# Will this change to a Trainium2 kernel pass its check?

The kernel runs 4 model parts in a row (lintf, samvit, mingru, tinystar) on the 8 cores of one Trainium2 chip. It is written with Tile and Bass and kept as a source tree under src/, which a build step joins into one file. The check builds it, runs it in the instruction-level simulator with the race detector on, and compares the outputs with a reference. The source before the change passes.

## The change

~~~diff
--- a/src/common/stream.py
+++ b/src/common/stream.py
@@ -10,7 +10,7 @@
     def __init__(self, program):
         self.nc = program.nc
         self.ring = [program.tc.alloc_semaphore(f"load{i}") for i in range(RING)]
-        self.order, self.issued = [], 0
+        self.order, self.issued, self.parked = [], 0, {}
         self.begin()
     def begin(self):
         self.count, self.live, self.done, self.flying = [0] * RING, {}, [], []
@@ -23,6 +23,11 @@
             self.issue(batch)
             if batch.name == name:
                 return
+    def park(self, batches):
+        self.parked |= {b.name: b for b in batches}
+    def unpark(self, *names):
+        for name in names:
+            self.issue(self.parked.pop(name))
     def hold(self, mark):
         if mark is not None:
             self.nc.sync.wait_ge(mark.sem, mark.count)
--- a/src/lintf/mix.py
+++ b/src/lintf/mix.py
@@ -50,6 +50,7 @@
 def stage(p, k, states):
     q = queries(p, k)
     residual(p)
+    p.stream.unpark("s.hank")
     spin(p, 4, 5)
     state = summed(p, states)
     mT = ratio(p, q, state)
--- a/src/lintf/mlp.py
+++ b/src/lintf/mlp.py
@@ -25,6 +25,7 @@
 def stage(p, x1):
     t, bank = p.t, p.bank[RESIDUAL]
     p.act.engine.preload_act_table(FN.Gelu_apprx_tanh)
+    p.stream.unpark("s.vec", "s.rows")
     spin(p, 4, 6)
     h2 = norm(p, x1)
     p.stream.through("s.wv", after=h2[0])
--- a/src/mingru/loads.py
+++ b/src/mingru/loads.py
@@ -3,15 +3,15 @@
 from src.mingru import config as C
 def batches(p):
     i, t = (lambda n: p.ins["mingru_" + n]), p.t
-    plain = lambda name, src: Batch("m." + name, pieces(t("m." + name), i(src).rearrange("(k p) n -> p k n", p=128), 0, i(src).shape[0] // 128, 4))
-    split = lambda name, src: Batch("m." + name, pieces(t("m." + name), tiled(i(src)), 0, 4, 1))
+    plain = lambda name, src: [Batch(f"m.{name}{c}", pieces(t("m." + name), i(src).rearrange("(k p) n -> p k n", p=128), 4 * c, 4 * c + 4, 4)) for c in range(i(src).shape[0] // 512)]
+    split = lambda name, src: [Batch(f"m.{name}{c}", pieces(t("m." + name), tiled(i(src)), 2 * c, 2 * c + 2, 1)) for c in range(2)]
     w = lambda name, src: Batch("m." + name, [(t("m." + name), tiled(i(src)))])
     row = lambda n: i(n).rearrange("(a n) -> a n", a=1)
     small = Batch("m.vec", tall_loads([i("b_u"), i("b_f")], t("m.vec")) + [
         (t("m.rows"), row("b_o")),
         (t("m.ga"), row("g_a").to_broadcast([C.OWN, C.WIDTH])),
         (t("m.gm"), row("g_m").to_broadcast([C.ROWS, C.WIDTH])),
-    ])
-    own = [small, w("wf", "w_f"), w("wu", "w_u"), w("wy", "w_y"), plain("wo", "w_o")]
-    return own, [split("gate", "w_mgate"), split("up", "w_mup"), plain("down", "w_mdown")]
+    ], "scalar")
+    own = [w("wf", "w_f"), w("wu", "w_u"), w("wy", "w_y"), *plain("wo", "w_o")]
+    return [small], own, split("gate", "w_mgate"), split("up", "w_mup"), plain("down", "w_mdown")
 
--- a/src/mingru/mlp.py
+++ b/src/mingru/mlp.py
@@ -22,25 +22,25 @@
 def stage(p, trail):
     t, rows = p.t, C.ROWS
     steps = [(r, t("m.gT")[:, r, :]) for r in range(8)]
-    x1 = onto(p, turned_product(p, p.bank[2], t("m.wo"), steps, rows, 4, [trail.there, p.stream.mark("m.wo")]), 2)
+    x1 = onto(p, turned_product(p, p.bank[2], t("m.wo"), steps, rows, 4, [trail.there, p.stream.mark("m.wo0", "m.wo1")]), 2)
     spin(p, 1, 6)
     root = t("root")[:, 0:1]
     m = mean_square(p, residual(p), t("m.xn2"), t("root")[:, 1:2], root, C.EPS, x1)
     xn = p.dve.after(m).scalar_tensor_tensor(t("m.xn2"), residual(p), root[:rows, :], t("m.gm"), ALU.mult, ALU.mult)
     (m,) = turn(p, t("m.xn2"), (0,), (FOUR,), xn)
     h2 = p.dve.after(m).tensor_copy(t("m.h2T"), bf16(p.bank[0])[:, 0 : 4 * rows].rearrange("p (k r) -> p k r", k=4))
-    p.stream.through("t.wv", after=h2)
+    p.stream.through("t.down", after=h2)
     hid = []
     for c, (gb, ub) in enumerate(RING):
         for b, w in ((gb, t("m.gate")), (ub, t("m.up"))):
             for n in range(4):
                 j = 4 * c + n
-                m = chain(p, p.bank[b].ap[:, n * rows : n * rows + rows], [(w[:, k, j * 128 : j * 128 + 128], t("m.h2T")[:, k, :]) for k in range(4)], [h2, p.stream.mark("m.gate", "m.up"), p.bank[b].free])
+                m = chain(p, p.bank[b].ap[:, n * rows : n * rows + rows], [(w[:, k, j * 128 : j * 128 + 128], t("m.h2T")[:, k, :]) for k in range(4)], [h2, p.stream.mark("m.gate0", "m.gate1", "m.up0", "m.up1"), p.bank[b].free])
             if b == gb:
                 view = lambda bank: bank.ap[:, 0 : 4 * rows].rearrange("p (n r) -> p n r", n=4)
                 g = p.act.after(m).activation(t("m.sg")[:, 4 * c : 4 * c + 4, :], view(p.bank[gb]), FN.Silu)
         hid.append(p.dve.after(m, g).tensor_tensor(t("m.hid")[:, 4 * c : 4 * c + 4, :], view(p.bank[ub]), t("m.sg")[:, 4 * c : 4 * c + 4, :], ALU.mult))
-    steps = [(t("m.hid")[:, j, :], t("m.down")[:, j, :], hid[j // 4], p.stream.mark("m.down")) for j in range(12)]
+    steps = [(t("m.hid")[:, j, :], t("m.down")[:, j, :], hid[j // 4], p.stream.mark(f"m.down{j // 4}")) for j in range(12)]
     m = chain(p, residual(p), steps, xn, part="next")
     return p.dve.after(m).tensor_copy(t("m.y2"), residual(p))
 
--- a/src/samvit/loads.py
+++ b/src/samvit/loads.py
@@ -9,10 +9,12 @@
     halves = i("w_o").rearrange("(a k p) n -> a p k n", a=2, p=128)
     pick = lambda a: halves[bass.ds(a, 1), :, :, :].rearrange("a p k n -> (a p) k n")
     up, down = tiled(i("w_up")), tiled(i("w_down"))
+    small = [
+        Batch("s.hank", [(t("s.hank"), bass.AP(i("pos_bias").tensor, 384, [[1, 128], [1023, 6], [1, 128]]))], "scalar"),
+        Batch("s.vec", wide_loads([i(n) for n in C.WIDE], t("s.wide")) + tall_loads([i(n) for n in C.TALL], t("s.tall")) + wide_loads([i("b_up")], t("s.bias")), "scalar"),
+        Batch("s.rows", wide_loads([i(n) for n in C.ROWS], t("s.rows")), "scalar"),
+    ]
     first = [
-        Batch("s.vec", wide_loads([i(n) for n in C.WIDE], t("s.wide")) + tall_loads([i(n) for n in C.TALL], t("s.tall")) + wide_loads([i("b_up")], t("s.bias"))),
-        Batch("s.rows", wide_loads([i(n) for n in C.ROWS], t("s.rows"))),
-        Batch("s.hank", [(t("s.hank"), bass.AP(i("pos_bias").tensor, 384, [[1, 128], [1023, 6], [1, 128]]))]),
         w("wq", "w_q"),
         w("wk", "w_k"),
         w("wv", "w_v"),
@@ -20,7 +22,7 @@
         Batch("s.far", [(t("s.far"), pick(1 - half))]),
         *[Batch(f"s.up{c}", pieces(t("s.up"), up, 2 * c, 2 * c + 2, 1)) for c in range(3)],
     ]
-    return first, [
+    return small, first, [
         *[Batch(f"s.down{c}", pieces(t("s.down"), down, 6 * c, 6 * c + 6, 2)) for c in range(2)],
     ]
 
--- a/src/samvit/mlp.py
+++ b/src/samvit/mlp.py
@@ -41,10 +41,10 @@
 def stage(p, heads):
     t = p.t
     p.act.engine.preload_act_table(FN.Gelu_apprx_tanh)
+    p.stream.unpark("m.vec", "t.vec")
     x1 = projected(p, heads)
     spin(p, 4, 6)
     h2, xh = norm(p, x1)
-    p.stream.through("t.vec", after=h2[0])
     hid = up_gelu(p, t("s.hid"), t("s.h2T"), t("s.up"), t("s.cols"), C.BIAS_UP, (0, 1, 6, 7), h2, [p.stream.mark("s.up0", "s.up1", "s.up2")] * 3)
     for c, out in enumerate(halves(p, PARTIAL)):
         steps = [bias_row(p, t("s.half"), C.ROW_DOWN, C.COLS[c], 128)]
--- a/src/schedule.py
+++ b/src/schedule.py
@@ -27,12 +27,12 @@
 from src.tinystar import total as t_total
 PLAN = [*consts.PLAN, *slots.PLAN, *l_plan.PLAN, *s_plan.PLAN, *m_plan.PLAN, *t_plan.PLAN]
 def fill(p, core):
-    first, second = s_loads.batches(p, core)
-    m_own, m_late = m_loads.batches(p)
-    vec, kn, vn, t_first, t_late = t_loads.batches(p, core)
-    small, gates, wo = m_own[:1], m_own[1:4], m_own[4:]
-    gate, up, down = m_late
-    for batches in (first, second, gates, [kn], small, [vec], [gate, up], wo, [down], t_first, [vn], t_late):
+    s_small, first, second = s_loads.batches(p, core)
+    m_small, own, gate, up, down = m_loads.batches(p)
+    t_small, keys, values, t_first, t_late = t_loads.batches(p, core)
+    for small in (s_small, m_small, t_small):
+        p.stream.park(small)
+    for batches in (first, second, own[:3], keys, own[3:], gate, up, down, t_first, values, t_late):
         p.stream.add(batches)
 def ahead(p):
     ready = m_scan.ahead(p)
@@ -54,7 +54,7 @@
             nc.gpsimd.remote_dma_hostgen_rebase()
             k, mine = l_attend.stage(p)
             states = exchange.gather(p, "states", t("l.states"), t("l.mine").rearrange("p j f -> p (j f)"), mine)
-            p.stream.through("s.rows", after=states.here)
+            p.stream.through("l.down1", after=states.here)
             y = l_mlp.stage(p, l_mix.stage(p, k, states))
             s_attend.ahead(p)
             s_attend.prepare(p)
@@ -65,31 +65,32 @@
             folds = m_windows.prepare(p)
             mT = s_scores.stage(p, qk, v)
             heads = exchange.swap(p, "heads", t("s.other"), t("s.mT").rearrange("p j r -> p (j r)"), mT)
-            p.stream.through("s.down1", after=heads.here)
+            p.stream.through("m.gate1", after=heads.here)
             s_mlp.early(p, mT)
             part = s_mlp.stage(p, heads)
             exchange.to_first(p, "y0", [(slots.by_rank(p.gathered["y0"]), t("l.pair")[:, 1, :])], None)
             halves = exchange.scatter(p, "halves", t("s.halves"), t("s.part"), part, "R (m S j) c -> S (R m j) c", m=4, j=4)
-            p.stream.through("m.gate", after=halves.here)
+            p.stream.through("m.up0", after=halves.here)
+            doubled = t_keys.double(p)
+            t_keys.turn(p, range(0, 5), (6, 7, 4, 5), doubled)
             p.act.engine.preload_act_table(FN.Silu)
             piece, y1 = m_windows.stage(p, folds, halves.there)
             pieces = exchange.gather(p, "pieces", t("m.pieces"), t("m.piece").rearrange("p k r -> p (k r)"), piece)
-            p.stream.through("m.wo", after=pieces.here)
+            p.stream.through("m.down0", after=pieces.here)
             ready = ahead(p)
-            t_keys.turn(p, range(0, 12), (4, 5, 6, 7), t_keys.double(p))
+            t_keys.turn(p, range(5, 8), (4, 5, 6, 7), doubled)
             warm.spin(p, 1, 4)
             g = m_scan.stage(p, pieces, ready)
             trail = exchange.scatter(p, "trail", t("m.gT"), t("m.g"), g)
-            p.stream.through("m.down", after=trail.here)
+            p.stream.through("t.vn", after=trail.here)
             m_mlp.early(p)
-            warm.spin(p, 1, 10)
+            t_keys.turn(p, range(8, 12), (3, 4, 5, 6), doubled)
+            warm.spin(p, 1, 3)
             y2 = m_mlp.stage(p, trail)
             t_query.prepare(p)
-            p.stream.through("t.vn")
             q, k, v = t_query.stage(p, y2)
             exchange.to_first(p, "y1y2", [(slots.by_fours(p.gathered["y1"]), t("m.y1")), (slots.by_fours(p.gathered["y2"]), t("m.y2"))], [y1, y2])
             mT = t_attend.stage(p, q, k, v)
-            p.stream.hold(mT)
             h2 = t_mlp.project(p, mT)
             h2s = exchange.gather(p, "h2s", t("t.h2s"), t("t.h2T").rearrange("p k r -> p (k r)"), h2)
             warm.spin(p, 6, 10)
--- a/src/tinystar/loads.py
+++ b/src/tinystar/loads.py
@@ -25,18 +25,20 @@
     plain = lambda name, src: Batch("t." + name, [(t("t." + name), i(src).rearrange("(k p) n -> p k n", p=128))])
     row = lambda n: i(n).rearrange("(a n) -> a n", a=1)
     table = p.nc.inline_tensor(selection(), name="row_selection")
-    own = [
+    small = [
         Batch("t.vec", wide_loads([i(n) for n in C.WIDE], t("t.wide")) + tall_loads([i(n) for n in C.TALL], t("t.tall")) + wide_loads([i("b_up")], t("t.bias")) + [
             (t("t.rows")[0:1, :], row("b_o")),
             (t("t.rows")[1:2, :], row("b_down")),
             (t("t.rows")[2:3, 0:64], row("b_k")),
             (t("t.rows")[2:3, 64:128], row("b_k")),
             (t("t.rows")[3:4, 0:64], row("b_v")),
-            (t("t.pick"), table[bass.ds(core, 1), :, :].rearrange("a i n -> (a i) n")),
-        ]),
+        ], "scalar"),
+    ]
+    keys = [
+        Batch("t.pick", [(t("t.pick"), table[bass.ds(core, 1), :, :].rearrange("a i n -> (a i) n"))]),
         Batch("t.kn", cache(p, core, "k", t("t.kn"))),
-        Batch("t.vn", cache(p, core, "v", t("t.vn"))),
     ]
+    values = [Batch("t.vn", cache(p, core, "v", t("t.vn")))]
     first = [Batch("t.wq", split(t("t.wq"), "w_q")), Batch("t.wk", split(t("t.wk")[:, :, 0, :], "w_k")), Batch("t.wv", split(t("t.wv"), "w_v"))]
-    return *own, first, [plain("wo", "w_o"), Batch("t.up", [(t("t.up"), tiled(i("w_up")))]), Batch("t.down", [(t("t.down"), tiled(i("w_down")))])]
+    return small, keys, values, first, [plain("wo", "w_o"), Batch("t.up", [(t("t.up"), tiled(i("w_up")))]), Batch("t.down", [(t("t.down"), tiled(i("w_down")))])]
 
--- a/src/tinystar/query.py
+++ b/src/tinystar/query.py
@@ -11,7 +11,7 @@
     columns(p, t("t.cols"), parts, 3, p.stream.mark("t.vec"), p.act)
     pool.tensor_copy(t("t.swap")[:, 0:64], t("ident")[:, 64:128])
     pool.tensor_copy(t("t.swap")[:, 64:128], t("ident")[:, 0:64])
-    pool.after(p.stream.mark("t.vec")).tensor_copy(t("t.sel"), t("t.pick"))
+    pool.after(p.stream.mark("t.pick")).tensor_copy(t("t.sel"), t("t.pick"))
 def prepare(p):
     pool, t = p.pool, p.t
     p.act.engine.preload_act_table(FN.Exp)
@@ -36,7 +36,6 @@
     hT = affine(p, t("t.hT"), src, C.TILES_A, C.GAIN_A, C.BIAS_A, m)
     p.bank[0].free = hT
     p.doubled = p.dve.after(p.stream.mark("t.wk")).tensor_copy(t("t.wk")[:, :, 1, :], t("t.wk")[:, :, 0, :])
-    p.stream.through("t.down", after=hT)
     q, qb = None, p.bank[1]
     for j in range(6):
         q = chain(p, qb.ap[:, j * B : j * B + B], cols_by(t("t.hT"), t("t.wq"), slice(j * 128, j * 128 + 128)), [hT, p.stream.mark("t.wq")])
~~~

## Review

The diff adds park and unpark to src/common/stream.py and gives several batches the queue name "scalar". How does Stream pick a semaphore and a count for a batch, on which engine does it issue it, and what do mark and through wait for?

~~~text
$ cat -n src/common/stream.py | sed -n '1,80p'
1	from src.common.isa import F32
2	from src.common.lanes import Mark
3	RING = 32
4	IN_FLIGHT = 4_000_000
5	LARGE = 60_000
6	class Batch:
7	    def __init__(self, name, loads, queue="sync"):
8	        self.name, self.loads, self.queue = name, loads, queue
9	class Stream:
10	    def __init__(self, program):
11	        self.nc = program.nc
12	        self.ring = [program.tc.alloc_semaphore(f"load{i}") for i in range(RING)]
13	        self.order, self.issued = [], 0
14	        self.begin()
15	    def begin(self):
16	        self.count, self.live, self.done, self.flying = [0] * RING, {}, [], []
17	    def add(self, batches):
18	        self.order += batches
19	    def through(self, name, after=None):
20	        self.hold(after)
21	        while True:
22	            batch = self.order.pop(0)
23	            self.issue(batch)
24	            if batch.name == name:
25	                return
26	    def hold(self, mark):
27	        if mark is not None:
28	            self.nc.sync.wait_ge(mark.sem, mark.count)
29	    def issue(self, batch):
30	        large = size_of(batch.loads[0][0]) >= LARGE
31	        groups = [[load] for load in batch.loads] if large else [batch.loads]
32	        self.live[batch.name] = [self.load(group, getattr(self.nc, batch.queue)) for group in groups]
33	    def load(self, loads, engine):
34	        slot = self.issued % RING
35	        self.issued += 1
36	        if self.count[slot]:
37	            engine.wait_ge(self.ring[slot], self.count[slot])
38	        self.count[slot] += 16 * len(loads)
39	        mark = Mark(self.ring[slot], self.count[slot])
40	        if engine is self.nc.sync:
41	            self.make_room(sum(size_of(dst) for dst, _ in loads), mark)
42	        for dst, src in loads:
43	            engine.dma_start(out=dst, in_=src).then_inc(self.ring[slot], 16)
44	        self.done += [(mark, dst) for dst, _ in loads]
45	        return mark
46	    def make_room(self, size, mark):
47	        while self.flying and sum(n for n, _ in self.flying) + size > IN_FLIGHT:
48	            _, oldest = self.flying.pop(0)
49	            self.nc.sync.wait_ge(oldest.sem, oldest.count)
50	        self.flying.append((size, mark))
51	    def mark(self, *names):
52	        return [self.live.get(n) for n in names]
53	    def finish(self, done):
54	        for mark, ap in self.done:
55	            t = ap.tensor
56	            done.setdefault((mark.sem, mark.count), []).append(t[tuple(slice(None) for _ in t.shape)])
57	def size_of(ap):
58	    n = 4 if ap.dtype == F32 else 2
59	    for k in ap.shape:
60	        n *= k
61	    return n
~~~

Line 52 of src/common/stream.py returns None for a batch not yet issued, so a mark taken before unpark loses its wait; lines 34 to 39 share 32 slots by issue count. From the schedule hunks: in which order do the stages run, and what is issued before each?

~~~text
$ cat -n src/schedule.py | sed -n '26,105p'
26	from src.tinystar import query as t_query
27	from src.tinystar import total as t_total
28	PLAN = [*consts.PLAN, *slots.PLAN, *l_plan.PLAN, *s_plan.PLAN, *m_plan.PLAN, *t_plan.PLAN]
29	def fill(p, core):
30	    first, second = s_loads.batches(p, core)
31	    m_own, m_late = m_loads.batches(p)
32	    vec, kn, vn, t_first, t_late = t_loads.batches(p, core)
33	    small, gates, wo = m_own[:1], m_own[1:4], m_own[4:]
34	    gate, up, down = m_late
35	    for batches in (first, second, gates, [kn], small, [vec], [gate, up], wo, [down], t_first, [vn], t_late):
36	        p.stream.add(batches)
37	def ahead(p):
38	    ready = m_scan.ahead(p)
39	    t_query.ahead(p)
40	    p.dve.after(p.stream.mark("t.vec")).tensor_scalar(p.t("t.eighth"), p.t("t.rows")[0:2, :], 0.125, None, ALU.mult)
41	    return ready
42	def run(tc, ins, outs):
43	    with ExitStack() as stack, tc.manual_schedule():
44	        p = Program(tc, ins, outs, PLAN, stack)
45	        t, nc = p.t, p.nc
46	        p.stream.add(l_loads.batches(p))
47	        side = nc.vector.snap(nc.vector.partition_id() // 4)
48	        p.gathered = slots.gathered(p)
49	        with p.section("stack"):
50	            p.stream.through("l.rows2")
51	            core = nc.sync.partition_id()
52	            fill(p, core)
53	            consts.make(p)
54	            nc.gpsimd.remote_dma_hostgen_rebase()
55	            k, mine = l_attend.stage(p)
56	            states = exchange.gather(p, "states", t("l.states"), t("l.mine").rearrange("p j f -> p (j f)"), mine)
57	            p.stream.through("s.rows", after=states.here)
58	            y = l_mlp.stage(p, l_mix.stage(p, k, states))
59	            s_attend.ahead(p)
60	            s_attend.prepare(p)
61	            warm.spin(p, 0, 6)
62	            rows = exchange.swap(p, "rows", t("l.pair")[:, 0, :], t("l.pair")[:, 1, :], y)
63	            p.stream.through("s.far", after=rows.here)
64	            qk, v = s_attend.stage(p, side, [y, rows.there])
65	            folds = m_windows.prepare(p)
66	            mT = s_scores.stage(p, qk, v)
67	            heads = exchange.swap(p, "heads", t("s.other"), t("s.mT").rearrange("p j r -> p (j r)"), mT)
68	            p.stream.through("s.down1", after=heads.here)
69	            s_mlp.early(p, mT)
70	            part = s_mlp.stage(p, heads)
71	            exchange.to_first(p, "y0", [(slots.by_rank(p.gathered["y0"]), t("l.pair")[:, 1, :])], None)
72	            halves = exchange.scatter(p, "halves", t("s.halves"), t("s.part"), part, "R (m S j) c -> S (R m j) c", m=4, j=4)
73	            p.stream.through("m.gate", after=halves.here)
74	            p.act.engine.preload_act_table(FN.Silu)
75	            piece, y1 = m_windows.stage(p, folds, halves.there)
76	            pieces = exchange.gather(p, "pieces", t("m.pieces"), t("m.piece").rearrange("p k r -> p (k r)"), piece)
77	            p.stream.through("m.wo", after=pieces.here)
78	            ready = ahead(p)
79	            t_keys.turn(p, range(0, 12), (4, 5, 6, 7), t_keys.double(p))
80	            warm.spin(p, 1, 4)
81	            g = m_scan.stage(p, pieces, ready)
82	            trail = exchange.scatter(p, "trail", t("m.gT"), t("m.g"), g)
83	            p.stream.through("m.down", after=trail.here)
84	            m_mlp.early(p)
85	            warm.spin(p, 1, 10)
86	            y2 = m_mlp.stage(p, trail)
87	            t_query.prepare(p)
88	            p.stream.through("t.vn")
89	            q, k, v = t_query.stage(p, y2)
90	            exchange.to_first(p, "y1y2", [(slots.by_fours(p.gathered["y1"]), t("m.y1")), (slots.by_fours(p.gathered["y2"]), t("m.y2"))], [y1, y2])
91	            mT = t_attend.stage(p, q, k, v)
92	            p.stream.hold(mT)
93	            h2 = t_mlp.project(p, mT)
94	            h2s = exchange.gather(p, "h2s", t("t.h2s"), t("t.h2T").rearrange("p k r -> p (k r)"), h2)
95	            warm.spin(p, 6, 10)
96	            part = t_mlp.stage(p, h2s)
97	            shares = exchange.scatter(p, "shares", t("t.shares"), t("t.part"), part, "R p (S c) -> S p R c")
98	            exchange.gather(p, "all", t("t.all"), t("t.y"), t_total.stage(p, shares))
99	        with tc.If(core == 0):
100	            outputs.copy(p, p.outs[0], p.gathered["y0"], 8)
101	            outputs.copy(p, p.outs[1], p.gathered["y1"], 4)
102	            n = 8 * m_config.CRIT
103	            outputs.copy(p, p.outs[2][m_config.LENGTH - n :, :], p.gathered["y2"][:n, :], 3)
104	            outputs.copy(p, p.outs[2][: m_config.LENGTH - n, :], p.gathered["y2"][n:, :], 7)
105	        nc.scalar.dma_start(out=p.outs[3], in_=t("t.all").rearrange("p s c -> p (s c)"))
~~~

The schedule lines show which stage follows which through; the old t.down, t.wo and t.up came only after line 88, and the diff moves them into src/mingru/mlp.py. Which other lines of src/ take a stream mark, a hold or a through, and do any keep a name that the diff splits or parks?

~~~text
$ grep -rnE 'stream\.|parked' src
src/tinystar/query.py:11:    columns(p, t("t.cols"), parts, 3, p.stream.mark("t.vec"), p.act)
src/tinystar/query.py:14:    pool.after(p.stream.mark("t.vec")).tensor_copy(t("t.sel"), t("t.pick"))
src/tinystar/query.py:38:    p.doubled = p.dve.after(p.stream.mark("t.wk")).tensor_copy(t("t.wk")[:, :, 1, :], t("t.wk")[:, :, 0, :])
src/tinystar/query.py:39:    p.stream.through("t.down", after=hT)
src/tinystar/query.py:42:        q = chain(p, qb.ap[:, j * B : j * B + B], cols_by(t("t.hT"), t("t.wq"), slice(j * 128, j * 128 + 128)), [hT, p.stream.mark("t.wq")])
src/tinystar/query.py:65:    v = chain(p, vb.ap[:B, 0:64], steps, [hT, vb.free, p.stream.mark("t.wv")])
src/tinystar/query.py:81:    p.bank[bank].free = p.dve.after(m, p.stream.mark("t.vn")).tensor_copy(dst, src)
src/tinystar/mlp.py:12:    m = turned_product(p, p.bank[1], t("t.wo"), [(k, t("t.mT")[:, k, :]) for k in range(6)], B, 6, [mT, p.stream.mark("t.wo")], onto=True)
src/tinystar/mlp.py:28:    hid = up_gelu(p, t("t.hid"), x, t("t.up"), t("t.cols"), C.BIAS_UP, (0, 1, 2), h2s.there, [p.stream.mark("t.up")] * 3, per_bank=1)
src/tinystar/mlp.py:31:        steps = [(t("t.sel"), t("t.x1")[:, C.COLS[c]]), bias_row(p, t("t.eighth"), C.ROW_DOWN, C.COLS[c], C.TOTAL)] + [(t("t.hid")[:, j, :], t("t.down")[:, j, C.COLS[c]], hid[j], p.stream.mark("t.down")) for j in range(3)]
src/tinystar/attend.py:41:            lane = p.pe.after(m, p.stream.mark("t.vn"), v if j == 5 else None, p.bank[MIX].free)
src/tinystar/keys.py:8:            lane = p.pe.after(ready, p.stream.mark("t.kn"), bank.free)
src/tinystar/keys.py:15:    return p.dve.after(p.stream.mark("t.kn")).tensor_copy(t("t.kn")[64:128, :, 5, :], t("t.kn")[0:64, :, 5, :])
src/samvit/mlp.py:18:        chain(p, out, steps, [p.bank[2].free, p.bank[3].free, p.stream.mark("s.own")], part="first")
src/samvit/mlp.py:23:        x1 = chain(p, out, [(other[:, k, :], t("s.far")[:, k, C.COLS[c]]) for k in range(3)], [heads.there, p.stream.mark("s.far")], part="next")
src/samvit/mlp.py:47:    p.stream.through("t.vec", after=h2[0])
src/samvit/mlp.py:48:    hid = up_gelu(p, t("s.hid"), t("s.h2T"), t("s.up"), t("s.cols"), C.BIAS_UP, (0, 1, 6, 7), h2, [p.stream.mark("s.up0", "s.up1", "s.up2")] * 3)
src/samvit/mlp.py:51:        steps += [(t("s.hid")[:, j, :], t("s.down")[:, j, C.COLS[c]], hid[j], p.stream.mark(f"s.down{j // 6}")) for j in range(12)]
src/samvit/attend.py:13:    columns(p, p.t("s.cols"), parts, 1, p.stream.mark("s.vec"), p.act)
src/samvit/attend.py:17:    p.dve.after(p.stream.mark("s.rows")).tensor_scalar(t("s.half")[:2, :], t("s.rows")[:2, :], 0.5, None, ALU.mult)
src/samvit/attend.py:19:        chain(p, p.bank[b].ap[:, 0:384], [(t("flip"), t("s.hank")[:, par::2, :])], [p.bank[b].free, p.stream.mark("s.hank")], part="first")
src/samvit/attend.py:42:        q = chain(p, qb.ap[:, 0:128], cols_by(t("s.hT"), t("s.wq"), s), [hT, p.stream.mark("s.wq"), qb.free])
src/samvit/attend.py:44:        k = chain(p, kb.ap[:, 0:128], cols_by(t("s.hT"), t("s.wk"), s), [p.stream.mark("s.wk"), kb.free])
src/samvit/attend.py:47:    v = chain(p, vb.ap[:, 0:384], rows_by(t("s.hT"), t("s.wv"), slice(0, 384)) + [bias_row(p, t("s.rows"), C.ROW_V, slice(0, 384), 128)], [p.stream.mark("s.wv", "s.rows"), vb.free])
src/samvit/attend.py:50:    p.stream.through("s.up2", after=hT[0])
src/schedule.py:36:        p.stream.add(batches)
src/schedule.py:40:    p.dve.after(p.stream.mark("t.vec")).tensor_scalar(p.t("t.eighth"), p.t("t.rows")[0:2, :], 0.125, None, ALU.mult)
src/schedule.py:46:        p.stream.add(l_loads.batches(p))
src/schedule.py:50:            p.stream.through("l.rows2")
src/schedule.py:57:            p.stream.through("s.rows", after=states.here)
src/schedule.py:63:            p.stream.through("s.far", after=rows.here)
src/schedule.py:68:            p.stream.through("s.down1", after=heads.here)
src/schedule.py:73:            p.stream.through("m.gate", after=halves.here)
src/schedule.py:77:            p.stream.through("m.wo", after=pieces.here)
src/schedule.py:83:            p.stream.through("m.down", after=trail.here)
src/schedule.py:88:            p.stream.through("t.vn")
src/schedule.py:92:            p.stream.hold(mT)
src/common/program.py:33:            self.stream.begin()
src/common/program.py:36:            self.stream.finish(done)
src/mingru/windows.py:23:    xn = p.dve.after(y, s, p.stream.mark("m.vec")).scalar_tensor_tensor(t("m.xn"), t("m.y1")[:, 0:512], root, t("m.ga"), ALU.mult, ALU.mult)
(58 lines in all)
~~~

Line 28 of src/schedule.py shows plans joined, but no addresses. Which lines of src/ name the plans?

~~~text
$ grep -rnE 'PLAN|Slot\(|def place' src
src/tinystar/plan.py:4:PLAN = [
src/samvit/plan.py:4:PLAN = [
src/schedule.py:28:PLAN = [*consts.PLAN, *slots.PLAN, *l_plan.PLAN, *s_plan.PLAN, *m_plan.PLAN, *t_plan.PLAN]
src/schedule.py:44:        p = Program(tc, ins, outs, PLAN, stack)
src/common/slots.py:3:PLAN = pack("recv", 0, ("l_attend", "t_sum"), [
src/common/consts.py:4:PLAN = pack("const", 0, (FIRST, LAST), [
src/mingru/plan.py:4:PLAN = [
src/build.py:181:    def place(name):
src/lintf/plan.py:4:PLAN = [
~~~

The first grep shows 40 of 58 lines, so marks in src/mingru/scan.py or lintf are not settled by it; the second gives four plan.py files and a pack call with named stages. At which offsets and for which stages do the mingru tiles lie, m.down and m.wo above others?

~~~text
$ cat -n src/mingru/plan.py | sed -n '1,70p'
1	from src.common.arena import pack
2	from src.common.isa import BF16, F32
3	FIRST, A, G, M, T = "l_attend", "m_scan", "m_gates", "m_mlp", "t_attend"
4	PLAN = [
5	    *pack("const", 1024, ("s_attend", M), [
6	        ("m.vec", (2, 128), BF16),
7	        ("m.cols", (128, 3), F32),
8	        ("m.rows", (1, 512), BF16),
9	        ("m.ga", (64, 512), BF16),
10	        ("m.gm", (40, 512), BF16),
11	        ("m.fold", (128, 64), BF16),
12	        ("m.order", (64, 40), BF16),
13	    ]),
14	    *pack("w3", 0, (FIRST, M), [
15	        ("m.wy", (128, 4, 128), BF16),
16	        ("m.wu", (128, 4, 128), BF16),
17	        ("m.wf", (128, 4, 128), BF16),
18	        ("m.wo", (128, 8, 512), BF16),
19	    ]),
20	    *pack("w1", 0, ("s_attend", M), [
21	        ("m.gate", (128, 4, 1536), BF16),
22	        ("m.up", (128, 4, 1536), BF16),
23	        ("m.down", (128, 12, 512), BF16),
24	    ]),
25	    *pack("act", 0, (A, T), [("m.y1", (64, 768), BF16)]),
26	    *pack("act", 2048, (A, M), [
27	        ("m.total", (64, 2), F32),
28	        ("m.junk", (64, 512), BF16),
29	        ("m.xn", (64, 512), BF16),
30	        ("m.piece", (128, 4, 48), BF16),
31	    ]),
32	    *pack("act", 5120, (A, M), [
33	        ("m.th", (128, 320), F32),
34	        ("m.keep", (128, 320), F32),
35	        ("m.feed", (128, 320), F32),
36	        ("m.trail", (128, 320), F32),
37	        ("m.side", (128, 320), F32),
38	        ("m.g", (128, 8, 40), BF16),
39	    ]),
40	    *pack("act", 12288, (A, T), [
41	        ("m.xn2", (40, 512), BF16),
42	        ("m.h2T", (128, 4, 40), BF16),
43	        ("m.sg", (128, 12, 40), F32),
44	        ("m.hid", (128, 12, 40), BF16),
45	        ("m.y2", (40, 512), BF16),
46	        ("m.yT", (128, 4, 40), BF16),
47	    ]),
48	]
~~~

src/mingru/plan.py lines 20 to 24 put m.gate, m.up and m.down in region w1 from s_attend to m_mlp, and lines 14 to 19 put m.wo in w3 through m_mlp. Now t.wo, t.up and t.down are loaded inside the mingru mlp: where do the tinystar tiles lie, and do they share those regions?

~~~text
$ cat -n src/tinystar/plan.py | sed -n '1,70p'
1	from src.common.arena import pack
2	from src.common.isa import BF16, F32
3	FIRST, A, M, S = "l_attend", "t_attend", "t_mlp", "t_sum"
4	PLAN = [
5	    *pack("const", 4608, ("s_attend", S), [
6	        ("t.wide", (4, 768), BF16),
7	        ("t.cols", (128, 60), F32),
8	        ("t.tall", (6, 128), BF16),
9	        ("t.sel", (12, 96), BF16),
10	        ("t.swap", (128, 128), BF16),
11	    ]),
12	    *pack("const", 15616, (FIRST, S), [
13	        ("t.bias", (1, 384), BF16),
14	        ("t.rows", (4, 768), BF16),
15	        ("t.eighth", (2, 768), BF16),
16	        ("t.pick", (12, 96), F32),
17	    ]),
18	    *pack("w4", 0, (FIRST, A), [
19	        ("t.kn", (128, 12, 6, 64), BF16),
20	        ("t.vn", (128, 12, 6, 64), BF16),
21	        ("t.kT", (128, 12, 3, 128), BF16),
22	    ]),
23	    *pack("w1", 36864, ("s_attend", A), [
24	        ("t.wq", (128, 6, 768), BF16),
25	        ("t.wk", (128, 6, 2, 64), BF16),
26	        ("t.wv", (128, 6, 64), BF16),
27	    ]),
28	    *pack("w2", 20480, ("m_scan", S), [
29	        ("t.wo", (128, 6, 768), BF16),
30	        ("t.up", (128, 6, 384), BF16),
31	        ("t.down", (128, 3, 768), BF16),
32	    ]),
33	    *pack("act", 2048, (A, S), [
34	        ("t.xn", (12, 768), BF16),
35	        ("t.hT", (128, 6, 12), BF16),
36	        ("t.hf", (128, 6, 12), F32),
37	        ("t.qT", (128, 6, 12), BF16),
38	        ("t.qq", (128, 12, 32), BF16),
39	        ("t.yT", (128, 6, 12), BF16),
40	        ("t.vnew", (12, 64), BF16),
41	        ("t.top", (128, 3), F32),
42	        ("t.tot", (128, 3, 2), F32),
43	        ("t.inv", (128, 3), F32),
44	        ("t.mix", (128, 3, 64), BF16),
45	        ("t.mT", (128, 6, 12), BF16),
46	        ("t.h2T", (128, 6, 12), BF16),
47	        ("t.x1", (12, 768), BF16),
48	        ("t.hid", (128, 3, 96), BF16),
49	    ]),
50	    *pack("w2", 0, (A, S), [
51	        ("t.pr", (128, 3, 2, 384), BF16),
52	        ("t.prT", (128, 3, 6, 128), BF16),
53	    ]),
54	    *pack("w2", 9216, (M, S), [
55	        ("t.part", (96, 768), BF16),
56	        ("t.y", (96, 96), BF16),
57	    ]),
58	]
~~~

src/tinystar/plan.py lines 28 to 32 put t.wo, t.up and t.down in w2 from m_scan, apart from m.down in w1, so the early t.down load meets no mingru weight in w1. Where do s.hank, s.wide, s.rows and the other samvit tiles lie, now loaded during lintf mix and mlp?

~~~text
$ cat -n src/samvit/plan.py | sed -n '1,70p'
1	from src.common.arena import pack
2	from src.common.isa import BF16, F32
3	FIRST, A, M = "l_attend", "s_attend", "s_mlp"
4	PLAN = [
5	    *pack("const", 7360, (FIRST, M), [
6	        ("s.wide", (4, 768), BF16),
7	        ("s.tall", (6, 128), BF16),
8	        ("s.cols", (128, 78), F32),
9	        ("s.bias", (1, 1536), BF16),
10	        ("s.rows", (3, 768), BF16),
11	        ("s.half", (3, 768), BF16),
12	    ]),
13	    *pack("w2", 0, (FIRST, M), [
14	        ("s.wq", (128, 6, 384), BF16),
15	        ("s.wk", (128, 6, 384), BF16),
16	        ("s.wv", (128, 6, 384), BF16),
17	        ("s.own", (128, 3, 768), BF16),
18	        ("s.far", (128, 3, 768), BF16),
19	        ("s.up", (128, 6, 1536), BF16),
20	        ("s.down", (128, 12, 768), BF16),
21	        ("s.hank", (128, 6, 128), BF16),
22	    ]),
23	    *pack("act", 0, (A, M), [
24	        ("s.x", (128, 1, 512), BF16),
25	        ("s.xn", (128, 768), BF16),
26	        ("s.mT", (128, 3, 128), BF16),
27	    ]),
28	    *pack("act", 4096, (A, M), [
29	        ("s.hT", (128, 6, 128), BF16),
30	        ("s.qT", (128, 3, 128), BF16),
31	        ("s.kT", (128, 3, 128), BF16),
32	        ("s.v", (128, 6, 64), BF16),
33	        ("s.top", (128, 2, 3), F32),
34	        ("s.sum", (128, 2, 3), F32),
35	        ("s.pr", (128, 2, 3, 128), BF16),
36	        ("s.prT", (128, 2, 3, 128), BF16),
37	    ]),
38	    *pack("act", 11392, (A, M), [
39	        ("s.xh", (128, 768), F32),
40	        ("s.h2T", (128, 6, 128), BF16),
41	        ("s.hid", (128, 12, 128), BF16),
42	        ("s.part", (128, 768), BF16),
43	    ]),
44	]
~~~

src/samvit/plan.py lines 5 to 21 keep s.hank, s.wide and s.rows from l_attend on, so their loads in lintf mix and mlp replace no earlier tile. The schedule hunk splits t_keys.turn into three, two of them with other bank lists. Which banks, waits, engines and tiles does src/tinystar/keys.py use for each index?

~~~text
$ cat -n src/tinystar/keys.py | sed -n '1,40p'
1	from src.common.turn import bf16
2	def turn(p, seqs, banks, ready=None):
3	    t = p.t
4	    for n, b in enumerate(seqs):
5	        bank = p.bank[banks[n % len(banks)]]
6	        dst = bf16(bank)[:, 0:384]
7	        for i in range(3):
8	            lane = p.pe.after(ready, p.stream.mark("t.kn"), bank.free)
9	            src = t("t.kn")[:, b, 2 * i : 2 * i + 2, :].rearrange("p j e -> p (j e)")
10	            m = (lane if i == 2 else lane.quiet).transpose(dst[:, i * 128 : i * 128 + 128], src, t("ident"))
11	        out = t("t.kT")[:, b, :, :].rearrange("p i n -> p (i n)")
12	        bank.free = p.dve.after(m).tensor_copy(out, dst) if n % 2 else p.act.after(m).copy(out, dst)
13	def double(p):
14	    t = p.t
15	    return p.dve.after(p.stream.mark("t.kn")).tensor_copy(t("t.kn")[64:128, :, 5, :], t("t.kn")[0:64, :, 5, :])
~~~

src/tinystar/keys.py lines 8 to 12 wait on t.kn and bank.free, write 384 columns of each bank, and renew bank.free from Activation or Vector. The diff puts turns around m_scan.ahead and m_scan.stage. Which banks does src/mingru/scan.py write and read there, and does it honour or renew bank.free?

~~~text
$ cat -n src/mingru/scan.py | sed -n '1,75p'
1	from src.common.isa import ALU, FN
2	from src.common.mm import chain
3	from src.common.vectors import columns
4	from src.mingru import config as C
5	def ahead(p):
6	    t = p.t
7	    m = columns(p, t("m.cols")[:, 0:2], [(t("m.vec"), [slice(0, 128)])], 2, p.stream.mark("m.vec"), p.act)
8	    return p.pool.after(m).tensor_scalar(t("m.cols")[:, 2:3], t("m.cols")[:, 1:2], C.SHIFT, 0.5, ALU.add, ALU.mult)
9	def stage(p, pieces, columns_ready):
10	    t, cols = p.t, p.t("m.cols")
11	    f, u, y = (p.bank[b].ap[:, 0 : C.LENGTH] for b in (4, 5, 6))
12	    x = t("m.pieces").rearrange("p r (k m j) -> p k m r j", k=4, j=4)
13	    over = lambda w: [(w[:, k, :], x[:, k, 0:10, :, :]) for k in range(4)]
14	    mf, mu, my = chain(p, f, over(t("m.wf")), [pieces.there, p.stream.mark("m.wf", "m.wu", "m.wy"), [p.bank[b].free for b in (4, 5, 6)]]), chain(p, u, over(t("m.wu"))), chain(p, y, over(t("m.wy")))
15	    th, keep, feed, trail, side = (t("m." + n) for n in ("th", "keep", "feed", "trail", "side"))
16	    a = p.act.after(mf, columns_ready).activation(th, f, FN.Tanh, bias=cols[:, 2:3], scale=0.5)
17	    k = p.dve.after(a).tensor_scalar(keep, th, 0.5, 0.5, ALU.mult, ALU.add)
18	    b = p.pool.after(a).tensor_scalar(feed, th, -0.5, 0.5, ALU.mult, ALU.add)
19	    d = p.dve.after(mu, b).scalar_tensor_tensor(feed, u, cols[:, 0:1], feed, ALU.add, ALU.mult)
20	    s = p.act.after(my).activation(side, y, FN.Silu)
21	    d = p.dve.after(k, d).tensor_tensor_scan(trail, keep, feed, 0.0, ALU.mult, ALU.add)
22	    split = lambda x, first, n: x[:, first : first + 8 * n].rearrange("p (m s j) -> p s m j", s=8, j=4)
23	    for dst, first, n in ((slice(0, C.CRIT), 8 * C.REST, C.CRIT), (slice(C.CRIT, C.ROWS), 0, C.REST)):
24	        out = t("m.g")[:, :, dst].rearrange("p s (m j) -> p s m j", j=4)
25	        m = p.dve.after(d, s).tensor_tensor(out, split(trail, first, n), split(side, first, n), ALU.mult)
26	    return m
~~~

src/mingru/scan.py lines 14 to 20 fill banks 4, 5 and 6, read by Activation, Vector and Activation, without renewing bank.free, while the diff now turns keys 9, 10 and 11 into them afterwards. Does early in src/mingru/mlp.py, which runs between, make PE wait for those reads?

~~~text
$ cat -n src/mingru/mlp.py | sed -n '1,26p'
1	from src.common.isa import ALU, FN
2	from src.common.mm import bias_row, chain
3	from src.common.norm import mean_square
4	from src.common.turn import bf16, turn
5	from src.common.thin import add_rows, turned_product
6	from src.common.vectors import FOUR
7	from src.common.warm import spin
8	from src.mingru import config as C
9	ALL = slice(0, 512)
10	RESIDUAL = 7
11	RING = ((1, 2), (3, 4), (5, 6))
12	def residual(p):
13	    return p.bank[RESIDUAL].ap[: C.ROWS, :]
14	def early(p):
15	    t = p.t
16	    chain(p, residual(p), [(t("m.order"), t("m.y1")[:, 0:512]), bias_row(p, t("m.rows"), 0, ALL, C.ROWS)], p.bank[RESIDUAL].free, part="first")
17	def onto(p, mark, bank):
18	    src, dst = p.bank[bank].ap[:, 0 : 4 * C.ROWS].rearrange("p (k r) -> p k r", k=4), p.t("m.yT")
19	    m = p.bank[bank].free = p.dve.after(mark).tensor_copy(dst, src)
20	    outs = [residual(p)[:, j * 128 : j * 128 + 128] for j in range(4)]
21	    return add_rows(p, outs, dst, m)
22	def stage(p, trail):
23	    t, rows = p.t, C.ROWS
24	    steps = [(r, t("m.gT")[:, r, :]) for r in range(8)]
25	    x1 = onto(p, turned_product(p, p.bank[2], t("m.wo"), steps, rows, 4, [trail.there, p.stream.mark("m.wo")]), 2)
26	    spin(p, 1, 6)
~~~

Early at line 14 of src/mingru/mlp.py waits for bank 7 through bank.free. Mark and p.pe.after come from src/common/lanes.py: does a lane add any wait beyond the marks passed to it?

~~~text
$ cat -n src/common/lanes.py | sed -n '1,60p'
1	EPOCH = [0]
2	class Mark:
3	    def __init__(self, sem, count):
4	        self.sem, self.count, self.epoch = sem, count, EPOCH[0]
5	class Quiet:
6	    def __init__(self, lane):
7	        self.lane = lane
8	    def __getattr__(self, op):
9	        return lambda *args, **how: self.lane.issue(op, False, args, how)
10	class Lane:
11	    def __init__(self, name, engine, sem):
12	        self.name, self.engine, self.sem = name, engine, sem
13	        self.quiet = Quiet(self)
14	        self.begin()
15	    def begin(self):
16	        self.count, self.covered, self.seen, self.touched = 0, True, {}, {}
17	    def after(self, *marks):
18	        for m in marks:
19	            if isinstance(m, (list, tuple)):
20	                self.after(*m)
21	            elif m is not None and m.epoch == EPOCH[0] and self.seen.get(id(m.sem), 0) < m.count:
22	                self.engine.wait_ge(m.sem, m.count)
23	                self.seen[id(m.sem)] = m.count
24	        return self
25	    def issue(self, op, marked, args, how):
26	        for a in (*args, *how.values()):
27	            tensor = getattr(a, "tensor", None)
28	            if tensor is not None and tensor.name not in self.touched:
29	                self.touched[tensor.name] = a
30	        inst = getattr(self.engine, op)(*args, **how)
31	        self.covered = marked
32	        if not marked:
33	            return None
34	        inst.then_inc(self.sem, 1)
35	        self.count += 1
36	        return Mark(self.sem, self.count)
37	    def __getattr__(self, op):
38	        return lambda *args, **how: self.issue(op, True, args, how)
~~~

A lane at lines 17 to 24 of src/common/lanes.py waits for the passed marks alone, so bank.free decides whether PE waits for the scan's reads. Which lines of src/ assign bank.free, and does any lie in the helpers chain, spin or the exchange between m_scan.stage and the third turn?

~~~text
$ grep -rnE '(\.free\b[^,)\]]*=[^=])|(\.free, )' src
src/tinystar/query.py:37:    p.bank[0].free = hT
src/tinystar/query.py:54:    p.bank[0].free = marks
src/tinystar/query.py:60:    kb.free = p.act.after(k).copy(t("t.kT")[64:128, :, 2, 64], kb.ap[64:128, 0:B])
src/tinystar/query.py:65:    v = chain(p, vb.ap[:B, 0:64], steps, [hT, vb.free, p.stream.mark("t.wv")])
src/tinystar/query.py:66:    vb.free = p.act.after(v).copy(t("t.vnew"), vb.ap[:B, 0:64])
src/tinystar/query.py:81:    p.bank[bank].free = p.dve.after(m, p.stream.mark("t.vn")).tensor_copy(dst, src)
src/tinystar/mlp.py:16:    x1 = add_rows(p, outs, t("t.yT"), [m, p.bank[4].free, p.bank[5].free], fresh=(0, 4))
src/tinystar/mlp.py:23:    p.bank[4].free = p.bank[5].free = p.act.after(xn).copy(t("t.x1"), row)
src/tinystar/attend.py:14:            lane = p.pe.after(q, k, p.bank[2 + 2 * g].free, p.bank[3 + 2 * g].free)
src/tinystar/attend.py:24:    p.bank[2 + 2 * g].free = p.bank[3 + 2 * g].free = m
src/tinystar/attend.py:33:    bank.free = p.dve.after(k).tensor_copy(t("t.prT")[:, g, :, :], dst)
src/tinystar/attend.py:49:    p.bank[MIX].free = d
src/tinystar/attend.py:57:    bank.free = d
src/tinystar/keys.py:12:        bank.free = p.dve.after(m).tensor_copy(out, dst) if n % 2 else p.act.after(m).copy(out, dst)
src/samvit/mlp.py:18:        chain(p, out, steps, [p.bank[2].free, p.bank[3].free, p.stream.mark("s.own")], part="first")
src/samvit/mlp.py:36:        p.bank[bank].free = m
src/samvit/mlp.py:39:    p.bank[2 * RESIDUAL].free = p.bank[2 * RESIDUAL + 1].free = xh
src/samvit/mlp.py:53:        m = p.bank[4 + c].free = p.dve.after(m, xh).tensor_tensor(t("s.part")[:, C.COLS[c]], out, t("s.xh")[:, C.COLS[c]], ALU.add)
src/samvit/scores.py:19:    bank.free = m
src/samvit/scores.py:37:    bank.free = m
src/samvit/attend.py:19:        chain(p, p.bank[b].ap[:, 0:384], [(t("flip"), t("s.hank")[:, par::2, :])], [p.bank[b].free, p.stream.mark("s.hank")], part="first")
src/samvit/attend.py:33:        p.bank[bank].free = m
src/samvit/attend.py:46:        qb.free, kb.free = q, k
src/samvit/attend.py:49:    vb.free = v
src/common/vectors.py:37:    p.bank[bank].free = out
src/common/gelu.py:19:        bank.free = marks[-1]
src/common/program.py:7:        self.ap, self.free = ap, None
src/common/program.py:32:                bank.free = None
src/common/elu.py:8:    bank.free = out_mark
src/mingru/windows.py:28:    low.free, twin.free, high.free, p.bank[3].free = y, s, c, piece
src/mingru/mlp.py:16:    chain(p, residual(p), [(t("m.order"), t("m.y1")[:, 0:512]), bias_row(p, t("m.rows"), 0, ALL, C.ROWS)], p.bank[RESIDUAL].free, part="first")
src/mingru/mlp.py:19:    m = p.bank[bank].free = p.dve.after(mark).tensor_copy(dst, src)
src/lintf/mix.py:22:    return chain(p, p.bank[RESIDUAL].ap, [(t("ident"), t("l.x")), bias], [p.bank[RESIDUAL].free, p.stream.mark("l.rows2")], part="first")
src/lintf/mix.py:27:    bank.free = p.act.after(m).copy(t("l.state").rearrange("p j f -> p (j f)"), out)
src/lintf/mix.py:43:    p.bank[0].free = p.bank[1].free = d
src/lintf/mix.py:48:    p.bank[2].free, p.bank[3].free = a, b
src/lintf/mlp.py:14:    bank.free = xn
src/lintf/mlp.py:22:        p.bank[b].free = m
src/lintf/mlp.py:33:    m = chain(p, bank.ap, [bias_row(p, t("l.rows"), C.ROW_DOWN, ALL, 128)] + steps, bank.free, part="next")
src/lintf/mlp.py:34:    bank.free = p.dve.after(m).tensor_copy(t("l.pair")[:, 1, :], bank.ap)
(43 lines in all)
~~~

The printed list assigns bank.free in two mingru places: src/mingru/windows.py:28 and src/mingru/mlp.py:19, plus src/tinystar/keys.py:12 for the turns; no scan.py line appears, and neither does the exchange or spin, though three of the 43 lines are unprinted. Does the check report the third turn's PE writes into banks 4, 5 and 6 against the scan's reads?

## Verdict

1. The change parks small loads for the Activation queue, regroups weight loads, and splits t_keys.turn in three; keys 8 to 11 now go to banks 3, 4, 5, 6 after m_scan.stage.
2. Names: stream.py:52 drops the wait of an unissued batch, but the renamed marks in the diff (m.wo0, m.gate0, m.down0, t.pick) follow their throughs.
3. Memory: samvit/plan.py:5-21 reserves s.hank, s.wide and s.rows from l_attend. tinystar/plan.py:28-32 puts t.wo, t.up and t.down in w2; mingru/plan.py:20-24 puts m.down in w1. Load slots shared by two queues (stream.py:34-39), m.vec's and t.vec's old neighbours in const, and the dropped hold(mT) stay open; likely harmless.
4. Heaviest: scan.py:11-14 fills banks 4, 5, 6 on PE. Activation reads bank 4 (line 16), Vector bank 5 (line 19), Activation bank 6 (line 20). No line there renews bank.free.
5. Before, the turns of all 12 keys stood ahead of the scan, and its chains waited for their bank.free. The mlp reused the banks after trail.there.
6. Now keys.py:8 waits for doubled, t.kn and, for banks 4, 5 and 6, the bank.free left by the second turn, older than the scan. Bank 3's mark, last renewed in ahead (src/tinystar/query.py:11 with src/common/vectors.py:37), is older than the scan too. early (mlp.py:16) waits for bank 7 alone, and lanes.py:17-24 adds no wait.
7. So PE can transpose into banks 4, 5, 6 while the scan still reads them: a data race.

Forecast: data race.

## The check

~~~text
tile_stack_lintf_samvit_mingru_tinystar.py: 46 modules, 1595 lines
E   concourse.bass_interp.WorkerRaceCondition: Worker process crashed during simulation: 1 (exit code 1), 2 (exit code 1), 3 (exit code 1), 4 (exit code 1), 5 (exit code 1), 6 (exit code 1), 7 (exit code 1), 8 (exit code 1)
E   Worker 1 raised bass_rust.PsumBankConflict: PSUM bank conflict (core 0): PE WRITE(pair2) and the earlier Activation READ(pair2) both use PSUM bank 4, partitions 0-31, and nothing orders them: the earlier instruction is Activation instruction #104 and engine PE is only synchronized with Activation instructions through #103. Two engines may not access one 2048-byte PSUM bank within the same 32-partition quadrant at the same time, reads included and whether or not their bytes overlap (here partitions 0-127 on Activation and 0-127 on PE): the bank is one single-ported RAM per partition and the hardware does not arbitrate. On trn2 the NEFF runs to completion and NRT reports TRAINIUM_NC_ERROR_TYPE_PSUM_COLLISION (NRT_EXEC_COMPLETED_WITH_ERR, code 1004), a colliding read can return corrupted data and a colliding Activation or DVE write is mostly dropped; measured for every pairing of a PE write, an Activation read or write and a DVE read or write in one block, clean across quadrants and across banks. Order the two with a semaphore wait, or put them on different banks. (neuron-cc's sched
E   Prior Instruction I-2505 : ACT Activation wait:S[lane_pool]>=15 out=[dt.float32@timed_kernel/m.th_2498_set:[[320, 128], [1, 320]]] in=[dt.float32@pair2_set:[[1024, 128], [1, 320]], dt.float32@timed_kernel/m.cols_2421_set+2:[[3, 128], [1, 1]], 0.5, 0] func=ActivationFunctionType.Tanh  update:S[lane_act]++1 layer=timed_kernel
E   Current Instruction I-2570 :  PE Matmult out=[dt.bfloat16@pair2_set:[[2048, 128], [1, 128]]] in=[dt.bfloat16@timed_kernel/ident_164_set:[[128, 128], [1, 128]], dt.bfloat16@timed_kernel/t.kn_156_set+3456:[[4608, 128], [1, 128]]] start_tensor_calc=True stop_tensor_calc=True is_transpose=True tile_size=(128, 128) tile_position=(0, 0)  layer=timed_kernel
E   Prior READ AP: PhysicalAccessPattern(ap=[[1024, 128], [1, 320]], offset=0, dtype=dt.float32, dynamic_ap_info=None, memref='pair2', memsetref='pair2_set', shape_register=None, bass_ap=None)
E   Current WRITE AP: PhysicalAccessPattern(ap=[[2048, 128], [1, 128]], offset=0, dtype=dt.bfloat16, dynamic_ap_info=None, memref='pair2', memsetref='pair2_set', shape_register=None, bass_ap=None)
E   Prior Instruction Traceback:
E     File "test_sim_stack_lintf_samvit_mingru_tinystar.py", line 1161, in test_tile_stack_lintf_samvit_mingru_tinystar
E       _rtest()
E     File "test_sim_stack_lintf_samvit_mingru_tinystar.py", line 867, in test_tile_stack_lintf_samvit_mingru_tinystar
E       _ret = tile_stack_lintf_samvit_mingru_tinystar_kernel(tc, ins, outs)
E     File "src/main.py:16, in tile_stack_lintf_samvit_mingru_tinystar_kernel
E       schedule__run(tc, ins, outs)
E     File "src/schedule.py:83, in schedule__run
E       g = mingru_scan__stage(p, pieces, ready)
E     File "src/mingru/scan.py:16, in mingru_scan__stage
E       a = p.act.after(mf, columns_ready).activation(th, f, common_isa__FN.Tanh, bias=cols[:, 2:3], scale=0.5)
E     File "src/common/lanes.py:38, in <lambda>
E       return lambda *args, **how: self.issue(op, True, args, how)
E     File "src/common/lanes.py:30, in issue
E       inst = getattr(self.engine, op)(*args, **how)
E   Current Instruction Traceback:
E     File "test_sim_stack_lintf_samvit_mingru_tinystar.py", line 1161, in test_tile_stack_lintf_samvit_mingru_tinystar
E       _rtest()
E     File "test_sim_stack_lintf_samvit_mingru_tinystar.py", line 867, in test_tile_stack_lintf_samvit_mingru_tinystar
E       _ret = tile_stack_lintf_samvit_mingru_tinystar_kernel(tc, ins, outs)
E     File "src/main.py:16, in tile_stack_lintf_samvit_mingru_tinystar_kernel
E       schedule__run(tc, ins, outs)
E     File "src/schedule.py:87, in schedule__run
E       tinystar_keys__turn(p, range(8, 12), (3, 4, 5, 6), doubled)
E     File "src/tinystar/keys.py:10, in tinystar_keys__turn
E       m = (lane if i == 2 else lane.quiet).transpose(dst[:, i * 128 : i * 128 + 128], src, t("ident"))
E     File "src/common/lanes.py:9, in <lambda>
E       return lambda *args, **how: self.lane.issue(op, False, args, how)
E     File "src/common/lanes.py:30, in issue
E       inst = getattr(self.engine, op)(*args, **how)
E   (The other workers' errors are in this exception's `raised`, and on stderr.)
1 failed
~~~

## Finding the cause

Yes: the check reports PE writing bank 4 from src/schedule.py:87 against the Tanh read at src/mingru/scan.py:16. The diff also puts the first turn ahead of m_windows.stage, whose line 28 assigns bank.free. Which banks does src/mingru/windows.py use, and does it wait for their bank.free?

~~~text
$ cat -n src/mingru/windows.py | sed -n '1,45p'
1	from src.common.isa import ALU, FN
2	from src.common.mm import chain
3	from src.common.turn import bf16, turn
4	from src.common.vectors import FOUR
5	from src.mingru import config as C
6	N = C.OWN
7	def prepare(p):
8	    t, ident = p.t, p.t("ident")
9	    p.pool.tensor_tensor(t("m.fold"), ident[:, 0:64], ident[:, 64:128], ALU.add)
10	    p.pool.tensor_copy(t("m.order")[:, 0 : C.CRIT], ident[:N, C.REST : C.ROWS])
11	    return p.pool.tensor_copy(t("m.order")[:, C.CRIT : C.ROWS], ident[:N, 0 : C.REST])
12	def stage(p, folds, halves):
13	    t, fold, src = p.t, p.t("m.fold"), p.t("s.halves")
14	    low, twin, high = p.bank[0], p.bank[1], p.bank[2]
15	    a = chain(p, low.ap[:N, :], [(fold, src[:, 0:512])], [folds, halves, low.free])
16	    b = chain(p, twin.ap[:N, :], [(fold, src[:, 0:512])], twin.free)
17	    c = chain(p, high.ap[:N, 0:256], [(fold, src[:, 512:768])], high.free)
18	    y = p.dve.after(a).tensor_copy(t("m.y1")[:, 0:512], low.ap[:N, :])
19	    total, root = t("m.total")[:, 0:1], t("m.total")[:, 1:2]
20	    s = p.act.after(b).activation(t("m.junk"), twin.ap[:N, :], FN.Square, accum_out=total)
21	    s = p.dve.after(s).tensor_scalar(root, total, 1.0 / C.WIDTH, C.EPS, ALU.mult, ALU.add)
22	    s = p.pool.after(s).tensor_tensor(root, root, t("half")[:N, :], ALU.pow)
23	    xn = p.dve.after(y, s, p.stream.mark("m.vec")).scalar_tensor_tensor(t("m.xn"), t("m.y1")[:, 0:512], root, t("m.ga"), ALU.mult, ALU.mult)
24	    c = p.act.after(c).copy(t("m.y1")[:, 512:768], high.ap[:N, 0:256])
25	    (m,) = turn(p, t("m.xn"), (3,), (FOUR,), xn)
26	    turned = bf16(p.bank[3])[:, 0 : 4 * N].rearrange("p (k r) -> p k r", k=4)
27	    piece = p.dve.after(m).tensor_copy(t("m.piece"), turned[:, :, 0 : C.SENT])
28	    low.free, twin.free, high.free, p.bank[3].free = y, s, c, piece
29	    return piece, c
~~~

src/mingru/windows.py uses banks 0 to 3 and assigns their bank.free at line 28, so the first turn's banks 4 to 7 do not meet it. The cause lies in the scan's three banks. Does recording the scan's reads in bank.free clear the conflict, and does another follow it?

The message names PSUM bank 4: the PE transpose from src/schedule.py:87 writes it while the Tanh of src/mingru/scan.py:16 may still read it, and PE is synchronized with Activation only through instruction 103, one short of 104. The scan fills banks 4, 5 and 6 (lines 11 to 14) and has them read at lines 16, 19 and 20, but leaves their bank.free at the marks of the second turn. The change's third turn, over keys 8 to 11 with banks (3, 4, 5, 6), runs after the scan and waits at src/tinystar/keys.py:8 for those stale marks. Before the change all turns preceded the scan. Banks 5 and 6 have the same gap.

~~~diff
--- a/src/mingru/scan.py
+++ b/src/mingru/scan.py
@@ -13,11 +13,11 @@
     over = lambda w: [(w[:, k, :], x[:, k, 0:10, :, :]) for k in range(4)]
     mf, mu, my = chain(p, f, over(t("m.wf")), [pieces.there, p.stream.mark("m.wf", "m.wu", "m.wy"), [p.bank[b].free for b in (4, 5, 6)]]), chain(p, u, over(t("m.wu"))), chain(p, y, over(t("m.wy")))
     th, keep, feed, trail, side = (t("m." + n) for n in ("th", "keep", "feed", "trail", "side"))
-    a = p.act.after(mf, columns_ready).activation(th, f, FN.Tanh, bias=cols[:, 2:3], scale=0.5)
+    a = p.bank[4].free = p.act.after(mf, columns_ready).activation(th, f, FN.Tanh, bias=cols[:, 2:3], scale=0.5)
     k = p.dve.after(a).tensor_scalar(keep, th, 0.5, 0.5, ALU.mult, ALU.add)
     b = p.pool.after(a).tensor_scalar(feed, th, -0.5, 0.5, ALU.mult, ALU.add)
-    d = p.dve.after(mu, b).scalar_tensor_tensor(feed, u, cols[:, 0:1], feed, ALU.add, ALU.mult)
-    s = p.act.after(my).activation(side, y, FN.Silu)
+    d = p.bank[5].free = p.dve.after(mu, b).scalar_tensor_tensor(feed, u, cols[:, 0:1], feed, ALU.add, ALU.mult)
+    s = p.bank[6].free = p.act.after(my).activation(side, y, FN.Silu)
     d = p.dve.after(k, d).tensor_tensor_scan(trail, keep, feed, 0.0, ALU.mult, ALU.add)
     split = lambda x, first, n: x[:, first : first + 8 * n].rearrange("p (m s j) -> p s m j", s=8, j=4)
     for dst, first, n in ((slice(0, C.CRIT), 8 * C.REST, C.CRIT), (slice(C.CRIT, C.ROWS), 0, C.REST)):
~~~

The PE transposes of keys 9, 10 and 11 now wait for the scan's reads of banks 4, 5 and 6, so the reported conflict should go away. The kernel likely passes; the load slots shared by two queues, m.vec's and t.vec's old neighbours in const, and the dropped hold(mT) are the points not worked through.

~~~text
tile_stack_lintf_samvit_mingru_tinystar.py: 46 modules, 1595 lines
Relative error of output 0 in the simulator: 2.730e-03
Relative error of output 1 in the simulator: 4.127e-03
Relative error of output 2 in the simulator: 5.167e-03
Relative error of output 3 in the simulator: 6.175e-03
1 passed
~~~

The fix was run again with one part left out at a time (lines of the changed kernel):
- src/mingru/scan.py:16: needed; without it: E   concourse.bass_interp.WorkerRaceCondition: Worker process crashed during simulation: 1 (exit code 1), 2 (exit code 1), 3 (exit code 1), 5 (exit code 1), 6 (exit code 1), 7 (exit code 1), 8 (exit c
- src/mingru/scan.py:19: needed; without it: E   concourse.bass_interp.WorkerRaceCondition: Worker process crashed during simulation: 1 (exit code 1), 2 (exit code 1), 3 (exit code 1), 4 (exit code 1), 5 (exit code 1), 6 (exit code 1), 7 (exit c

## Why

The change's third t_keys.turn (src/schedule.py:87) follows m_scan.stage and uses banks 3 to 6. The scan fills banks 4, 5 and 6 and reads them at src/mingru/scan.py:16, 19 and 20 without renewing bank.free, so for these banks src/tinystar/keys.py:8 waited for marks older than those reads. The run raised PsumBankConflict: PE's write to bank 4 was unordered against line 16's Tanh read. Renewing bank.free on all three lines passed; leaving out line 16 or 19 brought WorkerRaceCondition, its bank not printed. No run without line 20 is printed, so bank 6 is not isolated.

In these runs, turns after the scan failed while bank.free predated its reads and passed once it recorded them; the source before the change passed with every turn ahead of the scan, whose chains waited for bank.free.

Read before the verdict: src/common/stream.py:1-80, src/schedule.py:26-105, src/mingru/plan.py:1-70, src/tinystar/plan.py:1-70, src/samvit/plan.py:1-70, src/tinystar/keys.py:1-40, src/mingru/scan.py:1-75, src/mingru/mlp.py:1-26, src/common/lanes.py:1-60.
